# Will this change to a Trainium2 kernel pass its check?

The kernel runs 3 model parts in a row (starcoder3, gmlpb, pe) on the 8 cores of one Trainium2 chip. It is written with Tile and Bass and kept as a source tree under src/, which a build step joins into one file. The check builds it, runs it in the instruction-level simulator with the race detector on, and compares the outputs with a reference. The source before the change passes.

## The change

~~~diff
--- a/src/gmlp/plan.py
+++ b/src/gmlp/plan.py
@@ -16,7 +16,7 @@
     s.gate, s.gpT = d.take("gate", [64, 8, 192]), d.take("gpT", [128, 12, 64])
     s.gs = [d.take(f"gs{b}", [128, 192]) for b in (0, 1)]
     s.bs = [d.take(f"bs{b}", [128, 192]) for b in (0, 1)]
-    s.rows_a, s.rows_c = d.take("rows_a", [128, 1024]), d.take("rows_c", [128, 1024])
+    s.rows_a, s.rows_c = d.take("rows_a", [128, 1024]), region(s, "D", 28672).take("rows_c", [128, 1024])
     s.y1 = d.take("y1", [64, 512])
     s.gsm = d.take("gsm", [128, 48], F32)
     s.bin_rows, s.bout_rows = [s.rows_a, s.rows_c], [s.rows_a[96:97, :512], s.rows_a[96:97, 512:]]
--- a/src/main.py
+++ b/src/main.py
@@ -4,7 +4,6 @@
 def input_shard_spec():
     s, p = "starcoder3_", "pe_"
     spec = {s + n: (None, _8) for n in ("w_q", "w_o", "w_up")}
-    spec |= {s + n: (None, "core_a") for n in ("w_k", "w_v")}
     spec |= {s + n: ("core_a",) for n in ("b_k", "b_v")}
     spec |= {s + n: (_8,) for n in ("b_q", "b_o", "g_m", "b_m", "b_up")}
     spec[s + "w_down"] = (_8, None)
--- a/src/pe/order.py
+++ b/src/pe/order.py
@@ -37,11 +37,14 @@
     out.normalise(s, B(3))
     fill(s, 99)
     s.m["down_over"] = [(s.pe, s.pe.n)]
+    for j in (3, 4, 5):
+        down.send_group2(s, j)
     mlp.up(s, B(1, 2, 3))
-    down.pull(s, 2, 0, 5)
     out.send_residual(s)
+    for j in (3, 4):
+        down.own_block(s, j, B(0), s.dve)
     mlp.down(s, B(4, 5, 6, 7))
-    down.own(s, 2, 0, 5)
+    down.own_block(s, 5, B(0), s.dve)
     down.send_rows(s, 2)
     mlp.own(s, B(1, 2))
 
--- a/src/schedule.py
+++ b/src/schedule.py
@@ -15,7 +15,8 @@
     with ExitStack() as stack:
         s = State(tc, ins, stack)
         s.banks = Banks(s.arena)
-        s.pid = {"sp": tc.nc.sync.partition_id(), "pool": tc.nc.gpsimd.partition_id()}
+        nc = tc.nc
+        s.pid = {n: e.partition_id() for n, e in (("sp", nc.sync), ("pool", nc.gpsimd), ("dve", nc.vector), ("act", nc.scalar))}
         place(s)
         done = {}
         with tc.tile_critical(name="all", done=done):
--- a/src/star/attend.py
+++ b/src/star/attend.py
@@ -19,7 +19,7 @@
     r0, nb = span(t)
     n, pe = nb * 128, s.pe
     b, ps = ring.take(pe)
-    need = [s.m["qk", p, j] for p in range(1 if t < 3 else 2) for j in (0, 2 + h)]
+    need = [s.m["qk", p, j] for p in range(1 if t < 3 else 2) for j in (None, h)]
     pe.wait(*need, s.m["diag"], s.m["edge"], s.m["ident"])
     pe.e.matmul(ps[:, :n], lhsT=s.q[:, h, t * 128 : (t + 1) * 128], rhs=s.k[:, r0 * 128 : r0 * 128 + n], start=True, stop=False)
     if t >= 3:
--- a/src/star/config.py
+++ b/src/star/config.py
@@ -4,5 +4,5 @@
 SCALE = 0.088388348
 A, B = (0, 384), (384, 256)
 PASSES = (A, B)
-CHUNKS = ((0, 1), (1, 2), (3, 2))
+CHUNKS = ((0, 3), (3, 2))
 
--- a/src/star/down.py
+++ b/src/star/down.py
@@ -1,3 +1,4 @@
+from src.common.fold import fold
 from src.common.kit import ALU, rows
 from src.common.plan import region
 from src.star.config import N, CHUNKS, TILES, D
@@ -9,8 +10,9 @@
     s.bd80 = region(s, "E").take("bd80", [80, D])
     s.part = [region(s, "E", 10240).take("part0", [128, TILES, 512]), one, e.take("part2", [128, TILES, 1536])]
     at = 25600
-    s.red = [region(s, "E", at).take("red0", [80, 512]), region(s, "E", at + 1024).take("red1", [80, 1024]), e.take("red2", [80, 1536])]
+    s.red = [region(s, "E", at).take("red0", [80, 512]), region(s, "E", at + 1024).take("red1", [80, 1024])]
     s.y0 = region(s, "C").take("y0", [80, D])
+    s.got = region(s, "D").take("got", [80, 8, 1536])
     s.all0 = [s.nc.dram_tensor(f"all0_{g}", [640, 512 * n], s.y0.dtype) for g, (_, n) in enumerate(GROUPS)]
 def load(s, after):
     s.m["bd80"] = s.stream.load(s.bd80, s.ins[N + "b_down"].partition_broadcast(80), after)
@@ -54,6 +56,18 @@
     mark = s.dve.mark(s.dve.e.tensor_tensor(s.y0[p, js], s.red[g][p], x[p, js], ALU.add))
     s.m.setdefault(("y0", g), []).append(mark)
     s.m.setdefault("red_free", []).append(mark)
+def send_group2(s, j):
+    at = slice(512 * (j - 3), 512 * (j - 2))
+    marks = [m for (jj, _), m in s.m["partial", 2].items() if jj == j]
+    s.m["got", j] = s.exchange.scatter(f"dn{j}", s.got[:, :, at], s.part[2][:, :, at], "R (S p) i f -> S (i p) R f", marks)
+def own_block(s, j, ring, clock):
+    js = slice(j * 512, (j + 1) * 512)
+    res = (s.c["ident"][:80, :80], s.x2s.rearrange("p R f -> p (R f)")[:, js], s.m["x2b"])
+    b, ps, mark = fold(s, s.got[:, :, 512 * (j - 3) : 512 * (j - 2)], 80, s.m["got", j], ring, [res])
+    clock.wait(mark)
+    done = clock.mark(clock.e.copy(s.y0[:, js], ps) if clock is s.act else clock.e.tensor_copy(s.y0[:, js], ps))
+    ring.give(b, done)
+    s.m.setdefault(("y0", 2), []).append(done)
 def send_rows(s, g):
     f, w = GROUPS[g]
     out = s.all0[g][:, :].rearrange("(i s p) f -> s i p f", s=8, p=16)
--- a/src/star/first.py
+++ b/src/star/first.py
@@ -8,32 +8,33 @@
     f, b, d = region(s, "F"), region(s, "B"), region(s, "D")
     s.x = Ring([f.take(f"xin{i}", [128, D]) for i in range(3)])
     s.xn = Ring([f.take(f"xn{i}", [128, 1024]) for i in range(3)])
-    s.wq, s.wk, s.wv = (b.take(n, [128, 24, w]) for n, w in (("wq", 384), ("wk", 128), ("wv", 128)))
+    s.wq = b.take("wq", [128, 24, 384])
+    s.wkv = s.early.take("wkv", [128, 24, 4, 128])
     s.hT = (d.take("hTa", [128, 24, 384]), d.take("hTb", [128, 24, 256]))
     s.x80 = region(s, "D", 18432).take("x80", [80, D])
     s.ln_small = s.early.take("ln_small", [80, 48], F32)
     s.ln_all = s.early.take("ln_all", [128, TILES, 2], F32)
 def load_first(s):
     s.m["x"], s.x_read = {}, {}
-    s.m["wq"], s.m["wk"], s.m["wv"] = [], [], []
+    s.m["wq"], s.m["wkv"] = [], []
     x = s.ins[N + "x"]
     s.m["x80"] = [s.stream.load(s.x80[16 * i : 16 * i + 16, :], x[s.ds(s.pid["sp"] * 16 + 128 * i, 16), :]) for i in range(TILES)]
+    s.act.wait(*s.m["x80"])
     for t in range(3):
         count = Count(s.tc, f"x_tile{t}")
         s.m["x"][t] = count.add(s.act.e.dma_start(out=s.x.slots[t], in_=x[t * 128 : (t + 1) * 128, :]), 16)
-    _load_w(s, 0)
 def load_rest(s):
     s.sp.wait(s.m["ln_all"])
+    _load_w(s, 0)
     _load_w(s, 1)
     for t in (3, 4):
         s.m["x"][t] = s.stream.load(s.x.slots[t % 3], s.ins[N + "x"][t * 128 : (t + 1) * 128, :], s.x_read[t - 3])
         _load_w(s, t - 1)
 def _load_w(s, g):
     k = slice(6 * g, 6 * g + 6)
-    for n, w in (("wk", s.wk), ("wv", s.wv), ("wq", s.wq)):
-        s.m[n] += [s.stream.load(w[:, k], rows(s.ins[N + "w_" + n[1]])[:, k])] * 6
-def _load_x(s, t):
-    s.m["x"][t] = s.stream.load(s.x.slots[t % 3], s.ins[N + "x"][t * 128 : (t + 1) * 128, :], s.x_read.get(t - 3, ()))
+    marks = [s.stream.load(s.wkv[:, k, 2 * i : 2 * i + 2, :], rows(s.ins[N + w])[:, k].rearrange("p k (g c) -> p k g c", g=2)) for i, w in enumerate(("w_k", "w_v"))]
+    s.m["wkv"] += [marks] * 6
+    s.m["wq"] += [s.stream.load(s.wq[:, k], rows(s.ins[N + "w_q"])[:, k])] * 6
 def stats(s):
     dve, act, sm = s.dve, s.act, s.ln_small
     dve.wait(s.m["x80"])
--- a/src/star/order.py
+++ b/src/star/order.py
@@ -23,8 +23,10 @@
         first.finish(s, t)
     first.load_rest(s)
     first.gain(s, 0)
-    accs = [B(j).take(s.pe) for j in range(5)]
+    accs = [B(j).take(s.pe) for j in range(4)]
     for k in range(24):
+        if k % 6 == 0:
+            qkv.own_weights(s, k // 6)
         qkv.chunk(s, 0, k, accs)
         if k == 3:
             first.finish(s, 3)
@@ -32,22 +34,27 @@
             first.finish(s, 4)
     s.m["rows_gone"] = [(s.dve, s.dve.n), (s.pe, s.pe.n)]
     first.gain(s, 1, 4)
+    qkv.send_kv(s, 0, *accs[3], B(3))
+    for j in range(3):
+        qkv.evacuate(s, 0, j, *accs[j], B(j))
+        qkv.rotate(s, 0, j, s.turn_ring)
+    accs = B(0, 1)
+    s.score_ring, s.flip_ring, s.mix_ring = B(2, 3, 4), B(5, 6), B(7)
+    qkv.send_kv(s, 1, *qkv.block(s, 1, None, accs), accs)
     out.load(s, s.pid["sp"])
-    up.load(s, [s.m["tables"], s.m["ln_read"], *s.m["rows_gone"], (s.act, s.act.n)])
-    for j in range(5):
-        qkv.evacuate(s, 0, j, *accs[j], B(j))
-        if j != 1:
-            qkv.rotate(s, 0, j, s.turn_ring)
-    qkv.turn_v(s, (0, 1, 2), s.turn_ring)
-    s.score_ring, s.flip_ring, s.mix_ring = B(2, 3, 4), B(5, 6), B(7)
-    accs, units = B(0, 1), _units(s)
-    for j in range(5):
+    up.load(s, [s.m["tables"], s.m["ln_read"], *s.m["rows_gone"], s.m["acc", 0, 2], s.m["kv", 1]])
+    qkv.receive_kv(s, 0)
+    qkv.rotate(s, 0, None, s.flip_ring)
+    qkv.turn_v(s, (0, 1, 2), s.flip_ring)
+    units = _units(s)
+    for j in range(3):
         acc = qkv.block(s, 1, j, accs)
         qkv.evacuate(s, 1, j, *acc, accs)
-        if j != 1:
-            qkv.rotate(s, 1, j, s.flip_ring)
-        for _ in range(2 if j < 4 else 1):
+        qkv.rotate(s, 1, j, s.flip_ring)
+        for _ in range(3):
             next(units)
+    qkv.receive_kv(s, 1)
+    qkv.rotate(s, 1, None, s.flip_ring)
     qkv.turn_v(s, (3, 4), s.flip_ring)
     s.attention = units
 def _small_loads(s):
@@ -84,23 +91,21 @@
     norm2.turn(s, 3, s.flip_ring)
     norm2.normalise(s, 4)
     up.block(s, 0, 1, ring)
-    up.block(s, 0, 2, ring)
     norm2.turn(s, 4, s.flip_ring)
-    for m in range(3, 6):
+    down.send_residual(s)
+    for m in range(2, 6):
         up.block(s, 0, m, ring)
-    down.send_residual(s)
-    down.load(s, [s.m["h2", 4], *s.m["mixall_read"], *(s.m["acc", 1, j] for j in range(5))])
+    down.load(s, [s.m["h2", 4], *s.m["mixall_read"], *(s.m["acc", 1, j] for j in range(3)), s.m["vT", 1], s.m["kv_read", 1]])
     gplan.load_first(s, attention_over)
     down.add_bias(s)
+    s.down_ring = B(5, 6, 7, 0)
     for m in range(6):
         up.block(s, 1, m, ring)
-    s.down_ring = B(5, 6, 7, 0)
-    for t in range(3):
-        down.partial(s, 0, t, s.down_ring, (s.dve, s.act)[t % 2])
-    down.signal(s, 0, 0, 3)
-    for m in range(6):
-        up.block(s, 2, m, ring)
-        if m == 1:
+        if m == 2:
+            for t in range(3):
+                down.partial(s, 0, t, s.down_ring, (s.dve, s.act)[t % 2])
+            down.signal(s, 0, 0, 3)
+        if m == 3:
             down.pull(s, 0, 0, 3)
     up_over = [(s.pe, s.pe.n), (s.act, s.act.n)]
     down.partial(s, 0, 3, s.down_ring, s.dve)
@@ -116,7 +121,6 @@
         if j is None:
             return
         down.partial(s, j, t, s.down_ring, s.act)
-        if (j, t) in ((0, 4), (2, 4), (5, 4)):
-            g = {0: 0, 2: 1, 5: 2}[j]
-            down.signal(s, g, 4 if g == 0 else 0, 1 if g == 0 else 5)
+        if (j, t) in ((0, 4), (2, 4)):
+            down.signal(s, *((0, 4, 1) if j == 0 else (1, 0, 5)))
 
--- a/src/star/qkv.py
+++ b/src/star/qkv.py
@@ -5,7 +5,6 @@
 from src.common.plan import region
 from src.common.vectors import col
 from src.star.config import N, SCALE, T, PASSES
-BLOCKS = [("wk", 0, "b_k", 1.0), ("wv", 0, "b_v", 1.0), ("wq", 0, "b_q", SCALE), ("wq", 1, "b_q", SCALE), ("wq", 2, "b_q", SCALE)]
 def place(s):
     g = s.g
     s.q, s.k, s.vT, s.v = (g.take(n, sh) for n, sh in (("q", [128, 3, T]), ("k", [128, T]), ("vT", [128, T]), ("v", [128, 5, 128])))
@@ -13,42 +12,71 @@
     s.rope_s = Ring([g.take(f"rope_s{i}", [128, 384]) for i in range(4)])
     s.rope_a, s.rope_b = (Ring([g.take(f"rope_{n}{i}", [128, 384]) for i in range(2)]) for n in "ab")
     s.x2s = region(s, "G", at).take("x2s", [80, 8, 384])
+    c = region(s, "B", 18432)
+    s.wkv_own = c.take("wkv_own", [128, 24, 4, 16])
+    s.kv_own = [c.take(f"kv_own{p}", [128, n // 2]) for p, (_, n) in enumerate(PASSES)]
+    s.kv_all = [c.take(f"kv_all{p}", [128, 8, n // 2]) for p, (_, n) in enumerate(PASSES)]
+def own_weights(s, g):
+    k = slice(6 * g, 6 * g + 6)
+    s.dve.wait(*s.m["wkv"][6 * g])
+    s.m["wkv_own"] = [*s.m.get("wkv_own", []), *[s.dve.mark(s.dve.e.tensor_copy(s.wkv_own[:, k], s.wkv[:, k, :, s.ds(s.pid["dve"] * 16, 16)]))] * 6]
+def _kv(s, p, k, ps):
+    n = PASSES[p][1] // 2
+    w = s.wkv_own[:, k].rearrange("p a c -> p (a c)")
+    for h in range(2):
+        last = s.pe.e.matmul(ps[64 * h : 64 * h + 64, :n], lhsT=w, rhs=s.hT[p][:, k, h * n : (h + 1) * n], start=k == 0, stop=k == 23)
+    return last
 def chunk(s, p, k, accs):
     pe = s.pe
-    pe.wait(s.m["h", p][k], s.m["wq"][k], s.m["wk"][k], s.m["wv"][k])
+    pe.wait(s.m["h", p][k], s.m["wkv_own"][k], s.m["wq"][k])
     n = PASSES[p][1]
-    for j, (w, b, _, _) in enumerate(BLOCKS):
-        ins = pe.e.matmul(accs[j][1][:, :n], lhsT=getattr(s, w)[:, k, b * 128 : (b + 1) * 128], rhs=s.hT[p][:, k], start=k == 0, stop=k == 23)
+    last = _kv(s, p, k, accs[3][1])
+    if k == 23:
+        s.m["kv", p] = pe.mark(last)
+    for j in range(3):
+        last = pe.e.matmul(accs[j][1][:, :n], lhsT=s.wq[:, k, j * 128 : (j + 1) * 128], rhs=s.hT[p][:, k], start=k == 0, stop=k == 23)
         if k == 23:
-            s.m["acc", p, j] = pe.mark(ins)
+            s.m["acc", p, j] = pe.mark(last)
 def block(s, p, j, ring):
-    pe, (w, b, _, _) = s.pe, BLOCKS[j]
+    pe = s.pe
     n = PASSES[p][1]
     i, ps = ring.take(pe)
     for k in range(24):
         pe.wait(s.m["h", p][k])
-        ins = pe.e.matmul(ps[:, :n], lhsT=getattr(s, w)[:, k, b * 128 : (b + 1) * 128], rhs=s.hT[p][:, k], start=k == 0, stop=k == 23)
-    s.m["acc", p, j] = pe.mark(ins)
+        if j is None:
+            last = _kv(s, p, k, ps)
+        else:
+            last = pe.e.matmul(ps[:, :n], lhsT=s.wq[:, k, j * 128 : (j + 1) * 128], rhs=s.hT[p][:, k], start=k == 0, stop=k == 23)
+    s.m[("kv", p) if j is None else ("acc", p, j)] = pe.mark(last)
     return i, ps
+def send_kv(s, p, i, ps, ring):
+    n = PASSES[p][1] // 2
+    s.dve.wait(s.m["kv", p])
+    mark = s.dve.mark(s.dve.e.tensor_copy(s.kv_own[p], ps[:, :n]))
+    ring.give(i, mark)
+    s.m["kv_all", p] = s.exchange.gather(f"kv{p}", s.kv_all[p], s.kv_own[p], "R (b p) t -> S (R p) b t", [mark], p=16)
+    s.m["kv_read", p] = s.exchange.read
+def receive_kv(s, p):
+    act, (t0, n) = s.act, PASSES[p]
+    act.wait(s.m["kv_all", p], s.m["vec"])
+    every = s.kv_all[p].rearrange("p (h v g) t -> p h v g t", h=2, v=2)
+    group = s.ds(s.pid["act"] // 4, 1)
+    slot, k = s.rope_s.take(act)
+    cut = lambda ap: ap.rearrange("p (h t) -> p h t", h=2)
+    mark = act.mark(act.e.activation(cut(k[:, :n]), every[:, :, 0, group].squeeze(2), ACT.Identity, bias=col(s, N + "b_k"), scale=1.0))
+    s.m["raw_qk", p, None] = (slot, k, mark)
+    s.m["vT", p] = act.mark(act.e.activation(cut(s.vT[:, t0 : t0 + n]), every[:, :, 1, group].squeeze(2), ACT.Identity, bias=col(s, N + "b_v"), scale=1.0))
 def evacuate(s, p, j, i, ps, ring):
-    _, blk, bias, scale = BLOCKS[j]
-    t0, n = PASSES[p]
-    act = s.act
+    n, act = PASSES[p][1], s.act
     act.wait(s.m["acc", p, j], s.m["vec"])
-    if j == 1:
-        s.m["vT", p] = act.mark(act.e.activation(s.vT[:, t0 : t0 + n], ps[:, :n], ACT.Identity, bias=col(s, N + bias), scale=1.0))
-        ring.give(i, s.m["vT", p])
-        return
     slot, q = s.rope_s.take(act)
-    bias = s.bq_scaled[:, blk : blk + 1] if j >= 2 else col(s, N + bias)
-    mark = act.mark(act.e.activation(q[:, :n], ps[:, :n], ACT.Identity, bias=bias, scale=scale))
+    mark = act.mark(act.e.activation(q[:, :n], ps[:, :n], ACT.Identity, bias=s.bq_scaled[:, j : j + 1], scale=SCALE))
     ring.give(i, mark)
     s.m["raw_qk", p, j] = (slot, q, mark)
 def rotate(s, p, j, ring):
     slot, q, mark = s.m["raw_qk", p, j]
-    blk = BLOCKS[j][1]
     t0, n = PASSES[p]
-    out = s.k[:, t0 : t0 + n] if j == 0 else s.q[:, blk, t0 : t0 + n]
+    out = s.k[:, t0 : t0 + n] if j is None else s.q[:, j, t0 : t0 + n]
     turned = rope.apply(s, s.c["rot_half"], s.m["rot_half"], q[:, :n], mark, s.cos[:, t0 : t0 + n], s.sin[:, t0 : t0 + n], s.m["tables"], out, ring, [s.rope_a, s.rope_b])
     s.rope_s.give(slot, turned)
     s.m["qk", p, j] = turned
~~~

## Review

This first look asks which files make up src/, so that the places, exchanges and loads that the change touches can be followed.

~~~text
$ wc -l src/*
    1 src/NAME
  206 src/build.py
   33 src/common/arena.py
   21 src/common/banks.py
   41 src/common/clock.py
   26 src/common/consts.py
   62 src/common/exchange.py
   10 src/common/fold.py
    7 src/common/kit.py
   41 src/common/norm.py
   14 src/common/plan.py
   40 src/common/rope.py
   40 src/common/softmax.py
   19 src/common/state.py
   20 src/common/stream.py
   34 src/common/vectors.py
    2 src/gmlp/config.py
   56 src/gmlp/enter.py
   60 src/gmlp/gate.py
   35 src/gmlp/order.py
   45 src/gmlp/plan.py
   17 src/gmlp/pos.py
   18 src/main.py
   34 src/pe/attend.py
    5 src/pe/config.py
   37 src/pe/enter.py
   45 src/pe/mlp.py
   46 src/pe/order.py
   42 src/pe/out.py
   48 src/pe/plan.py
   41 src/pe/qkv.py
   64 src/schedule.py
   60 src/star/attend.py
    7 src/star/config.py
   60 src/star/down.py
   80 src/star/first.py
   41 src/star/norm2.py
  121 src/star/order.py
   37 src/star/out.py
   70 src/star/qkv.py
   23 src/star/up.py
 1709 total
~~~

The list showed 41 files in src/, with src/common/exchange.py at 62 lines. This look asks how scatter and gather in src/common/exchange.py wait, count and signal.

~~~text
$ cat -n src/common/exchange.py | sed -n '1,62p'
1	from concourse.replica_groups import CoreAddress, get_dma_mask_from_physical, logical_to_physical_core_id
2	from src.common.clock import Count
3	from src.common.kit import ALU
4	ALL = [list(range(8))]
5	LANES = 6
6	ROOT_TOTAL = 96
7	class Exchange:
8	    def __init__(self, tc, pool):
9	        self.tc, self.pool, self.n = tc, pool, 0
10	        self.lanes = [Count(tc, f"sent{i}") for i in range(LANES)]
11	        self.last, self.reads = [None] * LANES, []
12	    def _lane(self):
13	        i = self.n % LANES
14	        self.n += 1
15	        self.pool.wait(self.last[i])
16	        return i, self.lanes[i]
17	    def _send(self, name, out, in_, after, sizes, **form):
18	        arrived = Count(self.tc, "x_" + name)
19	        barrier = {} if self.n else dict(bir_kernel_barrier=ALL)
20	        i, lane = self._lane()
21	        self.pool.wait(*after)
22	        self.pool.e.remote_dma_broadcast_einops(out, in_, arrived.sem, lane.sem, sizes=sizes or None, **form, **barrier)
23	        self.last[i] = self.read = lane.expect(self.pool.e.remote_dma_broadcast_local_sem_inc)
24	        return arrived.expect(16)
25	    def signal(self, name, after=()):
26	        arrived = Count(self.tc, "x_" + name)
27	        i, lane = self._lane()
28	        self.pool.wait(*after)
29	        ins = self.pool.e.remote_sem_update_broadcast(arrived.sem, lane.sem).ins
30	        self.last[i] = lane.expect(ins.local_sem_inc())
31	        return arrived.expect(ins.remote_sem_inc())
32	    def pull(self, name, out, in_, pattern, ready, **sizes):
33	        read = Count(self.tc, "x_" + name)
34	        i, lane = self._lane()
35	        self.pool.wait(ready)
36	        ins = self.pool.e.remote_dma_broadcast_einops(out, in_, read.sem, lane.sem, reduce=pattern, op=ALU.add, sizes=sizes or None).ins
37	        self.last[i] = lane.expect(self.pool.e.remote_dma_broadcast_local_sem_inc)
38	        self.reads.append(read.expect(ins.remote_sem_inc()))
39	        return self.last[i], self.reads[-1]
40	    def gather(self, name, out, in_, pattern, after=(), **sizes):
41	        return self._send(name, out, in_, after, sizes, repeat=pattern)
42	    def scatter(self, name, out, in_, pattern, after=(), **sizes):
43	        return self._send(name, out, in_, after, sizes, rearrange=pattern)
44	    def to_root(self, name, out_of, in_, after=()):
45	        arrived = Count(self.tc, "x_" + name)
46	        i, lane = self._lane()
47	        self.pool.wait(*after)
48	        engines = {}
49	        for arm in self.pool.e.switch_core_id():
50	            rank = arm.logical % 8
51	            phys = logical_to_physical_core_id(arm.logical - rank, arm.node_id_4)
52	            root, mask = CoreAddress.from_physical(phys), get_dma_mask_from_physical(arm.pa.phys, phys)
53	            assert engines.setdefault(rank, mask) == mask
54	            self.pool.e.remote_dma(out_of(rank), in_, arrived.sem, lane.sem, root.pnc, root.rid, mask)
55	            n = 16 - mask.bit_count()
56	            if n:
57	                self.pool.e.nop().then_inc(lane.sem, n)
58	            if rank:
59	                self.pool.e.nop().then_inc(arrived.sem, ROOT_TOTAL)
60	        assert sum(m.bit_count() for m in engines.values()) == ROOT_TOTAL
61	        self.last[i] = self.read = lane.expect(16)
62	        return arrived.expect(ROOT_TOTAL)
~~~

src/common/exchange.py showed that a send waits for its lane and its after list on the pool engine, counts arrivals to 16, and that the first send carries a barrier. The list showed src/star/order.py at 121 lines. This look asks which work follows line 80 there.

~~~text
$ cat -n src/star/order.py | sed -n '80,121p'
80	    s.m["mixall_read"] = [(s.pe, s.pe.n)]
81	    attention_over = [(s.pe, s.pe.n), (s.dve, s.dve.n), (s.act, s.act.n), (s.pool, s.pool.n), *s.m["mix_read"]]
82	    ring = B(2, 3, 4)
83	    up.block(s, 0, 0, ring)
84	    norm2.turn(s, 3, s.flip_ring)
85	    norm2.normalise(s, 4)
86	    up.block(s, 0, 1, ring)
87	    up.block(s, 0, 2, ring)
88	    norm2.turn(s, 4, s.flip_ring)
89	    for m in range(3, 6):
90	        up.block(s, 0, m, ring)
91	    down.send_residual(s)
92	    down.load(s, [s.m["h2", 4], *s.m["mixall_read"], *(s.m["acc", 1, j] for j in range(5))])
93	    gplan.load_first(s, attention_over)
94	    down.add_bias(s)
95	    for m in range(6):
96	        up.block(s, 1, m, ring)
97	    s.down_ring = B(5, 6, 7, 0)
98	    for t in range(3):
99	        down.partial(s, 0, t, s.down_ring, (s.dve, s.act)[t % 2])
100	    down.signal(s, 0, 0, 3)
101	    for m in range(6):
102	        up.block(s, 2, m, ring)
103	        if m == 1:
104	            down.pull(s, 0, 0, 3)
105	    up_over = [(s.pe, s.pe.n), (s.act, s.act.n)]
106	    down.partial(s, 0, 3, s.down_ring, s.dve)
107	    down.signal(s, 0, 3, 1)
108	    down.pull(s, 0, 3, 1)
109	    gplan.load_second(s, up_over, s.m["sum", 0])
110	    eplan.load_early(s, up_over)
111	    down.own(s, 0, 0, 4)
112	    s.bulk = iter([(0, 4)] + [(j, t) for j in range(1, 6) for t in range(5)])
113	def fill(s, n):
114	    for _ in range(n):
115	        j, t = next(s.bulk, (None, None))
116	        if j is None:
117	            return
118	        down.partial(s, j, t, s.down_ring, s.act)
119	        if (j, t) in ((0, 4), (2, 4), (5, 4)):
120	            g = {0: 0, 2: 1, 5: 2}[j]
121	            down.signal(s, g, 4 if g == 0 else 0, 1 if g == 0 else 5)
~~~

This look asks how src/star/down.py places red, y0 and part, and which writer each has.

~~~text
$ cat -n src/star/down.py | sed -n '1,60p'
1	from src.common.kit import ALU, rows
2	from src.common.plan import region
3	from src.star.config import N, CHUNKS, TILES, D
4	GROUPS = ((0, 1), (1, 2), (3, 3))
5	def place(s):
6	    s.wd = region(s, "B").take("wd", [128, 6, D])
7	    e = region(s, "E")
8	    one = e.take("part1", [128, TILES, 1024])
9	    s.bd80 = region(s, "E").take("bd80", [80, D])
10	    s.part = [region(s, "E", 10240).take("part0", [128, TILES, 512]), one, e.take("part2", [128, TILES, 1536])]
11	    at = 25600
12	    s.red = [region(s, "E", at).take("red0", [80, 512]), region(s, "E", at + 1024).take("red1", [80, 1024]), e.take("red2", [80, 1536])]
13	    s.y0 = region(s, "C").take("y0", [80, D])
14	    s.all0 = [s.nc.dram_tensor(f"all0_{g}", [640, 512 * n], s.y0.dtype) for g, (_, n) in enumerate(GROUPS)]
15	def load(s, after):
16	    s.m["bd80"] = s.stream.load(s.bd80, s.ins[N + "b_down"].partition_broadcast(80), after)
17	    s.m["wd"] = s.stream.slices(s.wd, rows(s.ins[N + "w_down"]), 1)
18	def send_residual(s):
19	    s.m["x2s"] = s.exchange.scatter("x2", s.x2s, s.x2, "R (S p) i f -> S (i p) R f", [s.m["x2", t] for t in range(TILES)])
20	    s.m["residual_sent"] = s.exchange.read
21	def add_bias(s):
22	    x = s.x2s.rearrange("p R f -> p (R f)")
23	    s.dve.wait(s.m["x2s"], s.m["bd80"])
24	    s.m["x2b"] = s.dve.mark(s.dve.e.tensor_tensor(x, x, s.bd80, ALU.add))
25	def partial(s, j, t, ring, clock):
26	    pe = s.pe
27	    g = next(i for i, (f, n) in enumerate(GROUPS) if f <= j < f + n)
28	    at = 512 * (j - GROUPS[g][0])
29	    c = next(i for i, (f, n) in enumerate(CHUNKS) if f <= t < f + n)
30	    b, ps = ring.take(pe)
31	    pe.wait(s.m["hid", c])
32	    for k in range(6):
33	        pe.wait(s.m["wd"][k])
34	        last = pe.e.matmul(ps, lhsT=s.hid[:, k, t * 128 : (t + 1) * 128], rhs=s.wd[:, k, j * 512 : (j + 1) * 512], start=k == 0, stop=k == 5)
35	    done = pe.mark(last)
36	    over = (s.m["mixall_read"], s.m.get("x2b"), s.m.get(("part_read", 0)) if g == 2 else None)
37	    clock.wait(done, *over)
38	    out = s.part[g][:, t, at : at + 512]
39	    mark = clock.mark(clock.e.copy(out, ps) if clock is s.act else clock.e.tensor_copy(out, ps))
40	    ring.give(b, mark)
41	    s.m.setdefault(("partial", g), {})[j, t] = mark
42	def signal(s, g, t0, n):
43	    s.m["ready", g, t0] = s.exchange.signal(f"rdy{g}_{t0}", [m for (_, t), m in s.m["partial", g].items() if t0 <= t < t0 + n])
44	def pull(s, g, t0, n):
45	    s.pool.wait(*s.m["mixall_read"], *s.m.get("red_free", []))
46	    done, read = s.exchange.pull(f"dn{g}_{t0}", s.red[g][16 * t0 : 16 * (t0 + n)], s.part[g][:, t0 : t0 + n], "R (S p) i f -> S (i p) f", s.m["ready", g, t0])
47	    s.m.setdefault(("sum", g), []).append(done)
48	    s.m.setdefault(("part_read", g), []).append(read)
49	def own(s, g, t0, n):
50	    f, w = GROUPS[g]
51	    p, js = slice(16 * t0, 16 * (t0 + n)), slice(f * 512, (f + w) * 512)
52	    s.dve.wait(s.m["sum", g], s.m["x2b"])
53	    x = s.x2s.rearrange("p R f -> p (R f)")
54	    mark = s.dve.mark(s.dve.e.tensor_tensor(s.y0[p, js], s.red[g][p], x[p, js], ALU.add))
55	    s.m.setdefault(("y0", g), []).append(mark)
56	    s.m.setdefault("red_free", []).append(mark)
57	def send_rows(s, g):
58	    f, w = GROUPS[g]
59	    out = s.all0[g][:, :].rearrange("(i s p) f -> s i p f", s=8, p=16)
60	    s.m["all0", g] = s.exchange.to_root(f"y0_{g}", lambda rank: out[rank], s.y0[:, f * 512 : (f + w) * 512], s.m["y0", g])
~~~

src/schedule.py is the file that sets s.pid and calls place in the change. This look asks in which order the plans are placed and how the star, pe and gmlp phases follow each other.

~~~text
$ cat -n src/schedule.py | sed -n '1,64p'
1	from contextlib import ExitStack
2	from src.common import consts, vectors
3	from src.common.banks import Banks
4	from src.common.clock import Ring
5	from src.common.kit import F32
6	from src.common.plan import region
7	from src.common.state import State
8	from src.gmlp import order as gmlp
9	from src.gmlp import plan as gplan
10	from src.pe import order as pe
11	from src.pe import plan as eplan
12	from src.star import attend, down, first, norm2, out, qkv, up
13	from src.star import order as star
14	def run(tc, ins, outs):
15	    with ExitStack() as stack:
16	        s = State(tc, ins, stack)
17	        s.banks = Banks(s.arena)
18	        s.pid = {"sp": tc.nc.sync.partition_id(), "pool": tc.nc.gpsimd.partition_id()}
19	        place(s)
20	        done = {}
21	        with tc.tile_critical(name="all", done=done):
22	            star.front(s)
23	            star.back(s)
24	            gmlp.run(s)
25	            pe.run(s)
26	            finish(s, done)
27	        with tc.If(s.pid["sp"] == 0):
28	            store(tc.nc, s, outs)
29	def place(s):
30	    g = s.g = region(s, "G")
31	    consts.place(s, g)
32	    vectors.place(s, g)
33	    s.cos, s.sin = g.take("cos", [128, 640]), g.take("sin", [128, 640])
34	    s.eps, s.bq_scaled = g.take("eps", [128, 1], F32), g.take("bq_scaled", [128, 3], F32)
35	    early = s.early = region(s, "A")
36	    s.wide = Ring([early.take(f"wide{i}", [128, 5, 128]) for i in range(2)])
37	    s.raw_tables = [early.take(n + "_raw", [128, 5, 64]) for n in ("cos", "sin")]
38	    first.place(s)
39	    out.place(s)
40	    norm2.place(s)
41	    s.q_byte = g.at_ - g.first
42	    qkv.place(s)
43	    up.place(s)
44	    attend.place(s)
45	    down.place(s)
46	    gplan.place(s)
47	    eplan.place(s)
48	def finish(s, done):
49	    s.pool.wait(*s.exchange.last, *s.exchange.reads)
50	    s.pool.mark(s.pool.e.nop())
51	    shown = {"all2": s.all2, "out1": s.out1, **{("all0", g): t for g, t in enumerate(s.all0)}}
52	    for key, t in shown.items():
53	        count, n = s.m[key]
54	        done[count.sem, n] = [t[:, :]]
55	    rest = [t[:] for t in s.arena.placed]
56	    for e in (s.pe, s.act, s.dve, s.pool):
57	        done[e.sem, e.n] = []
58	    done[s.act.sem, s.act.n] = rest + [b[:] for b in s.arena.banks]
59	def store(nc, s, outs):
60	    for g, (f, n) in enumerate(down.GROUPS):
61	        nc.sync.dma_start(out=outs[0][:, f * 512 : (f + n) * 512], in_=s.all0[g][:, :])
62	        if g == 0:
63	            nc.sync.dma_start(out=outs[1], in_=s.out1[:, :])
64	    nc.sync.dma_start(out=outs[2], in_=s.all2[:, :])
~~~

The change calls region with a name and an offset. This look asks how src/common/plan.py turns those into places and how large each region is.

~~~text
$ cat -n src/common/plan.py | sed -n '1,14p'
1	from src.common.arena import Region
2	from src.common.kit import KB
3	SPANS = {
4	    "G": (0, 30),
5	    "A": (30, 66),
6	    "B": (66, 102),
7	    "C": (102, 120),
8	    "D": (120, 150),
9	    "E": (150, 180),
10	    "F": (180, 206),
11	}
12	def region(s, span, first=0, last=None):
13	    a, b = SPANS[span]
14	    return Region(s.arena, a * KB + first, a * KB + last if last else b * KB)
~~~

src/schedule.py showed gmlp.run placed after star.back. This look asks what src/gmlp/plan.py places in D and E, so that rows_c and got can be set against their neighbours.

~~~text
$ cat -n src/gmlp/plan.py | sed -n '1,45p'
1	from src.common.kit import BF, F32, rows
2	from src.common.plan import region
3	from src.gmlp.config import N
4	def place(s):
5	    f, c, a = region(s, "F"), region(s, "C", 6144), region(s, "A")
6	    s.win = [f.take("win0", [128, 4, 3072]), a.take("win1", [128, 4, 3072])]
7	    s.wout = [c.take("wout0", [128, 12, 512]), a.take("wout1", [128, 12, 512])]
8	    d = region(s, "D")
9	    s.wpos_raw = d.take("wpos_raw", [128, 4, 512])
10	    old = region(s, "G", s.xown_byte)
11	    s.posT = [old.take(f"posT{b}", [128, 4, 512]) for b in (0, 1)]
12	    s.gX = d.take("gX", [64, 512], F32)
13	    s.gxn, s.ghT = d.take("gxn", [64, 512]), d.take("ghT", [128, 4, 64])
14	    s.uv = d.take("uv", [128, 1536])
15	    s.sv, s.mixed = d.take("sv", [128, 4, 192]), d.take("mixed", [128, 4, 192])
16	    s.gate, s.gpT = d.take("gate", [64, 8, 192]), d.take("gpT", [128, 12, 64])
17	    s.gs = [d.take(f"gs{b}", [128, 192]) for b in (0, 1)]
18	    s.bs = [d.take(f"bs{b}", [128, 192]) for b in (0, 1)]
19	    s.rows_a, s.rows_c = d.take("rows_a", [128, 1024]), d.take("rows_c", [128, 1024])
20	    s.y1 = d.take("y1", [64, 512])
21	    s.gsm = d.take("gsm", [128, 48], F32)
22	    s.bin_rows, s.bout_rows = [s.rows_a, s.rows_c], [s.rows_a[96:97, :512], s.rows_a[96:97, 512:]]
23	def load_first(s, after):
24	    st, ins = s.stream, s.ins
25	    s.m["win", 0] = st.slices(s.win[0], rows(ins[N + "w_in0"]), 1, after)
26	    s.m["wout", 0] = st.slices(s.wout[0], rows(ins[N + "w_out0"]), 6)
27	def _rows(s, out, b):
28	    return [s.stream.load(out[32 * i : 32 * i + 1, :], b[i * 1024 : (i + 1) * 1024].unsqueeze(0)) for i in range(3)]
29	def load_second(s, up_over, quiet):
30	    st, ins = s.stream, s.ins
31	    s.sp.wait(*up_over)
32	    s.m["bin", 0] = _rows(s, s.rows_a, ins[N + "b_in0"])
33	    s.sp.wait(*quiet)
34	    s.m["wpos", 0] = st.load(s.wpos_raw, rows(ins[N + "w_pos0"]))
35	    s.m["bout"] = [st.load(s.bout_rows[b], ins[N + f"b_out{b}"].unsqueeze(0)) for b in (0, 1)]
36	    s.m["gsbs"] = []
37	    for b in (0, 1):
38	        s.m["gsbs"] += [st.load(s.gs[b], ins[N + f"g_s{b}"].partition_broadcast(128)), st.load(s.bs[b], ins[N + f"b_s{b}"].partition_broadcast(128))]
39	def load_block1(s, after):
40	    s.m["win", 1] = s.stream.slices(s.win[1], rows(s.ins[N + "w_in1"]), 1, after)
41	    s.m["bin", 1] = _rows(s, s.rows_c, s.ins[N + "b_in1"])
42	def load_pos1(s):
43	    s.m["wpos", 1] = s.stream.load(s.wpos_raw, rows(s.ins[N + "w_pos1"]), s.m["pos_turned", 0])
44	def load_wout1(s, after):
45	    s.m["wout", 1] = s.stream.slices(s.wout[1], rows(s.ins[N + "w_out1"]), 6, after)
~~~

The gmlp tiles in D other than rows_c take 23232 bytes in src/gmlp/plan.py; with the change they all lie below rows_c. This look asks what src/pe/plan.py places and loads, since own_block runs inside the pe phase.

~~~text
$ cat -n src/pe/plan.py | sed -n '1,48p'
1	from src.common import softmax
2	from src.common.clock import Ring
3	from src.common.kit import F32, rows
4	from src.common.plan import region
5	from src.pe.config import N, T, D, TILES
6	def place(s):
7	    f, a, c, b = region(s, "F"), region(s, "A"), region(s, "C", 6144), region(s, "B")
8	    s.ew = {n: f.take("e" + n, [128, k, m]) for n, k, m in (("w_k", 8, 128), ("w_q", 8, 128), ("w_v", 8, 128), ("w_o", 8, 128), ("w_up", 8, 512), ("w_down", 4, D))}
9	    s.all1 = c.take("all1", [128, 4, 512])
10	    s.emixall = c.take("emixall", [128, 8, T])
11	    s.els = c.take("els", [128, 128])
12	    s.ehT, s.eh2, s.ex2s = a.take("ehT", [128, 8, T]), a.take("eh2", [128, 8, T]), a.take("ex2s", [48, 8, 128])
13	    s.eq, s.ek, s.evT = (a.take(n, [128, T]) for n in ("eq", "ek", "evT"))
14	    s.ev = a.take("ev", [128, TILES, 128])
15	    s.exn = Ring([a.take(f"exn{i}", [128, 512]) for i in range(2)])
16	    s.epT = Ring([a.take(f"epT{i}", [128, TILES, T]) for i in range(2)])
17	    s.e_soft = softmax.rings(a, "esm", T)
18	    s.emix, s.ehown = a.take("emix", [128, T]), a.take("ehown", [128, T])
19	    s.ex2, s.exown = a.take("ex2", [128, TILES, 128]), a.take("exown", [128, TILES, 128])
20	    s.ehid = a.take("ehid", [128, 4, T])
21	    s.ehn = Ring([a.take(f"ehn{i}", [128, 128]) for i in range(2)])
22	    s.ejunk = a.take("ejunk", [128, 128])
23	    s.epart, s.egot, s.y2 = b.take("epart", [128, TILES, D]), b.take("egot", [128, 8, D]), b.take("y2", [48, D])
24	    s.elm = region(s, "E", 28672).take("elm", [48, D])
25	    s.ebo = region(s, "F", 24 * 1024 + 1536).take("ebo", [1, 128])
26	    s.all2 = s.nc.dram_tensor("all2", [T, D], s.y2.dtype)
27	    s.out1 = s.nc.dram_tensor("out1", [512, 512], s.y2.dtype)
28	    g = region(s, "G", 2304, 4864)
29	    s.ecos, s.esin = g.take("ecos", [128, T]), g.take("esin", [128, T])
30	    s.eraw = [g.take(f"eraw{i}", [128, TILES, 32]) for i in range(2)]
31	    q = region(s, "G", s.xown_byte, s.xown_byte + 4096)
32	    r = region(s, "G", s.xown_byte + 8192, s.q_byte)
33	    s.ewide = Ring([r.take("ewide0", [128, TILES, 128])])
34	    s.e_rope = [Ring([x.take(f"erope_{n}{i}", [128, T]) for i in range(2)]) for n, x in zip("sab", (q, q, r))]
35	    s.est, s.egot_st, s.etot = q.take("est", [128, TILES, 2], F32), q.take("egot_st", [128, 8, TILES, 2], F32), q.take("etot", [128, TILES, 2], F32)
36	    s.esmall, s.eln = q.take("esmall", [128, 4, TILES], F32), q.take("eln", [128, TILES, 8], F32)
37	def load_early(s, after):
38	    st, ins = s.stream, s.ins
39	    s.m["etab"] = [st.load(r, ins[N + n].rearrange("(t p) w -> p t w", p=128), after) for n, r in zip(("cos", "sin"), s.eraw)]
40	    s.m["ebo"] = st.load(s.ebo, ins[N + "b_o"].unsqueeze(0))
41	    s.m["ebd"] = st.load(s.rows_c[96:97, :], ins[N + "b_down"].unsqueeze(0))
42	def load(s, after):
43	    for n in s.ew:
44	        s.m["e", n] = s.stream.slices(s.ew[n], rows(s.ins[N + n]), 8, after)
45	    s.m["els"] = s.stream.load(s.els, s.ins[N + "ls_a"].partition_broadcast(128))
46	    s.m["elm"] = s.stream.load(s.elm, s.ins[N + "ls_m"].partition_broadcast(48), s.m["mixall_read"])
47	def store_y1(s):
48	    s.m["out1"] = s.stream.load(s.out1[:, :].rearrange("(i p) f -> p i f", p=128), s.all1, [s.m["all1"]])
~~~

The change adds sends and own_block calls in src/pe/order.py. This look asks what stands before and after them there on each engine and ring.

~~~text
$ cat -n src/pe/order.py | sed -n '1,46p'
1	from src.common import consts
2	from src.pe import attend, enter, mlp, out, plan, qkv
3	from src.star import down
4	from src.star.order import fill
5	def run(s):
6	    B = s.banks.ring
7	    consts.build_late(s)
8	    qkv.tables(s, B(1, 2))
9	    fill(s, 4)
10	    enter.own_columns(s, s.pid["pool"])
11	    plan.store_y1(s)
12	    enter.normalise(s, [B(i) for i in (1, 2, 3, 4)])
13	    down.pull(s, 1, 0, 5)
14	    big, small = B(1, 2), B(3, 4)
15	    for n in ("w_k", "w_q", "w_v"):
16	        qkv.evacuate(s, n, qkv.block(s, n, big), big, small)
17	    qkv.turn_v(s, small)
18	    sr, tr, mr = B(1, 2), B(3, 4), B(5)
19	    for u in range(9):
20	        if u < 6:
21	            attend.scores(s, u, sr)
22	            attend.soften(s, u, sr)
23	        if u in (5, 8):
24	            attend.product(s, (u - 5) // 3, mr)
25	        if 2 <= u < 8:
26	            attend.turn(s, u - 2, tr)
27	        if u in (1, 3, 5, 7):
28	            fill(s, 1)
29	    attend.send(s)
30	    down.own(s, 1, 0, 5)
31	    down.send_rows(s, 1)
32	    fill(s, 3)
33	    for t in range(3):
34	        out.tile(s, t, B(1, 2))
35	    out.send_stats(s)
36	    fill(s, 4)
37	    out.normalise(s, B(3))
38	    fill(s, 99)
39	    s.m["down_over"] = [(s.pe, s.pe.n)]
40	    mlp.up(s, B(1, 2, 3))
41	    down.pull(s, 2, 0, 5)
42	    out.send_residual(s)
43	    mlp.down(s, B(4, 5, 6, 7))
44	    down.own(s, 2, 0, 5)
45	    down.send_rows(s, 2)
46	    mlp.own(s, B(1, 2))
~~~

The gmlp phase runs between star.back and pe.run. This look asks what src/gmlp/order.py orders and where fill is called.

~~~text
$ cat -n src/gmlp/order.py | sed -n '1,35p'
1	from src.gmlp import enter, gate, plan, pos
2	from src.pe import plan as eplan
3	from src.star import down
4	from src.star.order import fill
5	def run(s):
6	    ring, big = s.banks.ring(1, 2), s.banks.ring(3, 4)
7	    x, ready = s.y0[:64, :512], s.m["y0", 0]
8	    plan.load_block1(s, [(s.pe, s.pe.n)])
9	    for b in (0, 1):
10	        enter.norm_in(s, b, x, ready)
11	        fill(s, 2)
12	        enter.turn(s, b, ring)
13	        enter.project(s, b, big)
14	        if b == 0:
15	            win0_over = (s.pe, s.pe.n)
16	            pos.turn(s, 0, ring, s.act)
17	            plan.load_pos1(s)
18	            down.pull(s, 0, 4, 1)
19	        enter.send_side(s, b)
20	        if b == 0:
21	            down.own(s, 0, 4, 1)
22	        fill(s, 2 if b == 0 else 4)
23	        gate.mix(s, b, big)
24	        if b == 0:
25	            pos.turn(s, 1, ring, s.act)
26	            plan.load_wout1(s, [s.m["gate"]])
27	        fill(s, 1 if b == 0 else 2)
28	        out = (s.gX, s.y1)[b]
29	        ready = [gate.leave(s, b, ring, x, out)]
30	        if b == 0:
31	            down.send_rows(s, 0)
32	            eplan.load(s, [win0_over, (s.pe, s.pe.n)])
33	        x = out
34	    gate.send(s, ready[0])
35	    s.m["block1_over"] = [(s.pe, s.pe.n), (s.dve, s.dve.n), (s.act, s.act.n)]
~~~

This look asks what src/pe/mlp.py waits for and which banks and tiles its up, down and own use around the new own_block calls.

~~~text
$ cat -n src/pe/mlp.py | sed -n '1,45p'
1	from src.common.fold import fold
2	from src.common.kit import ALU, ACT
3	from src.common.vectors import col
4	from src.pe.config import N, T, D, TILES
5	def up(s, ring):
6	    pe, act = s.pe, s.act
7	    for m in range(4):
8	        b, ps = ring.take(pe)
9	        pe.wait(s.m["e", "w_up"], s.m["eh2"])
10	        for k in range(8):
11	            last = pe.e.matmul(ps[:, :T], lhsT=s.ew["w_up"][:, k, m * 128 : (m + 1) * 128], rhs=s.eh2[:, k], start=k == 0, stop=k == 7)
12	        done = pe.mark(last)
13	        act.wait(done)
14	        mark = act.mark(act.e.activation(s.ehid[:, m], ps[:, :T], ACT.Gelu_apprx_tanh, bias=col(s, N + "b_up", m), scale=1.0))
15	        ring.give(b, mark)
16	    s.m["ehid"] = mark
17	def down(s, ring):
18	    pe, marks = s.pe, []
19	    for j in range(2):
20	        for t in range(TILES):
21	            b, ps = ring.take(pe)
22	            pe.wait(s.m["e", "w_down"], s.m["ehid"])
23	            for k in range(4):
24	                last = pe.e.matmul(ps, lhsT=s.ehid[:, k, t * 128 : (t + 1) * 128], rhs=s.ew["w_down"][:, k, j * 512 : (j + 1) * 512], start=k == 0, stop=k == 3)
25	            done = pe.mark(last)
26	            clock = s.dve if t % 2 else s.act
27	            clock.wait(done, *s.m["down_over"])
28	            out = s.epart[:, t, j * 512 : (j + 1) * 512]
29	            mark = clock.mark(clock.e.copy(out, ps) if clock is s.act else clock.e.tensor_copy(out, ps))
30	            ring.give(b, mark)
31	            marks.append(mark)
32	        s.m["egot", j] = s.exchange.scatter(f"edn{j}", s.egot[:48, :, j * 512 : (j + 1) * 512], s.epart[:, :, j * 512 : (j + 1) * 512], "R (S p) i f -> S (i p) R f", marks)
33	def own(s, ring):
34	    dve, marks = s.dve, []
35	    for j in range(2):
36	        js = slice(512 * j, 512 * j + 512)
37	        bias = (s.c["ones"][96:97, :48], s.rows_c[96:97, js], s.m["ebd"])
38	        b, ps, mark = fold(s, s.egot[:48, :, js], 48, s.m["egot", j], ring, [bias])
39	        dve.wait(mark, s.m["elm"], s.m["ex2s"], *s.m["down_over"])
40	        m = dve.mark(dve.e.tensor_tensor(s.y2[:, js], ps, s.elm[:, js], ALU.mult))
41	        ring.give(b, m)
42	        dve.wait(m)
43	        marks.append(dve.mark(dve.e.tensor_tensor(s.y2[:, js], s.y2[:, js], s.ex2s.rearrange("p R f -> p (R f)")[:, js], ALU.add)))
44	    out = s.all2[:, :].rearrange("(i s p) f -> s i p f", s=8, p=16)
45	    s.m["all2"] = s.exchange.to_root("y2", lambda rank: out[rank], s.y2, marks)
~~~

The pull of group 2 that made pool wait for every core before the edn scatters into B is gone. This look asks whether src/pe/out.py orders the eh2 gather and the stats after the fills on the PE.

~~~text
$ cat -n src/pe/out.py | sed -n '1,42p'
1	from src.common import norm
2	from src.common.banks import half
3	from src.common.kit import ALU, ACT
4	from src.common.vectors import col
5	from src.pe.config import N, T, D, TILES
6	def tile(s, t, ring):
7	    pe, dve, act = s.pe, s.dve, s.act
8	    b, ps = ring.take(pe)
9	    o = ps[:, :128]
10	    pe.wait(s.m["ebo"], s.m["e", "w_o"])
11	    pe.e.matmul(o, lhsT=s.c["ones"][0:1, :], rhs=s.ebo, start=True, stop=False)
12	    pe.wait(s.m["emixall"])
13	    for k in range(8):
14	        last = pe.e.matmul(o, lhsT=s.emixall[:, k, t * 128 : (t + 1) * 128], rhs=s.ew["w_o"][:, k], start=False, stop=k == 7)
15	    done = pe.mark(last)
16	    slot, d = s.ehn.take(dve)
17	    dve.wait(done, s.m["els"], s.m["exown"])
18	    m = dve.mark(dve.e.tensor_tensor(d, o, s.els, ALU.mult))
19	    ring.give(b, m)
20	    dve.wait(m)
21	    x2 = dve.mark(dve.e.scalar_tensor_tensor(s.ex2[:, t], d, 1.0, s.exown[:, t], ALU.mult, ALU.add, accum_out=s.est[:, t, 0:1]))
22	    s.ehn.give(slot, x2)
23	    act.wait(x2, s.m.get(("ex2", t - 1)))
24	    s.m["ex2", t] = act.mark(act.e.activation(s.ejunk, s.ex2[:, t], ACT.Square, accum_out=s.est[:, t, 1:2]))
25	def send_stats(s):
26	    s.m["est"] = s.exchange.gather("est", s.egot_st, s.est, "R p i t -> S p R i t", [s.m["ex2", t] for t in range(TILES)])
27	def send_residual(s):
28	    s.m["ex2s"] = s.exchange.scatter("ex2", s.ex2s, s.ex2, "R (S p) i f -> S (i p) R f", [s.m["ex2", t] for t in range(TILES)])
29	def normalise(s, ring):
30	    dve, pe = s.dve, s.pe
31	    norm.finish(s, s.egot_st, s.etot, s.esmall, TILES, D, s.m["est"])
32	    b, ps = ring.take(pe)
33	    for t in range(TILES):
34	        slot, hn = s.ehn.take(dve)
35	        mark = dve.mark(dve.e.tensor_scalar(hn, s.ex2[:, t], s.etot[:, t, 0:1], s.esmall[:, 1, t : t + 1], ALU.subtract, ALU.mult))
36	        pe.wait(mark)
37	        done = pe.mark(pe.e.transpose(half(ps)[:, t * 128 : (t + 1) * 128], hn, s.c["ident"]))
38	        s.ehn.give(slot, done)
39	    dve.wait(done)
40	    mark = dve.mark(dve.e.tensor_scalar(s.ehown, half(ps)[:, :T], col(s, N + "g_m"), col(s, N + "b_m"), ALU.mult, ALU.add))
41	    ring.give(b, mark)
42	    s.m["eh2"] = s.exchange.gather("eh", s.eh2, s.ehown, "R p t -> S p R t", [mark])
~~~

src/pe/out.py showed that the eh2 gather follows the PE transposes of normalise, hence the matmuls on the PE of the fills before it.

## Verdict

1. The change splits K/V columns over cores, merges two h2 chunks and replaces the pull of group 2 by scatters.
2. got covers D 0 to 24576, over gmlp tiles ending at 23232; rows_c moves to 28672 to 30720. Normalise waits for est from every core, sent after gmlp, before pool sends dn3.
3. The weightiest risk: the removed pull held pool until every core had finished with wd, under egot. The fills before normalise total 13 in gmlp and 4+4+3+4 in pe, over 26 blocks, so they end before normalise; its transposes follow them on PE, the eh2 gather follows the transposes, and mlp.up waits for eh2.
4. The x2s early scatter still waits for each x2. Bank 0 is credited before own_block.

Forecast: passes.

## The check

~~~text
tile_stack_starcoder3_gmlpb_pe.py: 39 modules, 1593 lines
Relative error of output 0 in the simulator: 5.282e-03
Relative error of output 1 in the simulator: 7.833e-03
Relative error of output 2 in the simulator: 8.509e-03
1 passed
~~~

## What the pass rests on

The changed kernel passed with relative errors up to 8.509e-03, so no hazard fired. The next run is to find out what the check reports when the gather of kv_own1 no longer waits for the DVE copy that send_kv makes from the split K/V accumulator.

In send_kv the list [mark] makes the pool engine wait for the DVE copy into kv_own before the gather reads it. For pass 1 no other pool wait that was read orders that pair: gain on pool waits for raw and vec marks made before the block, while the copy waits for kv 1, set by the PE after 24 later steps. Without it each core likely sends kv_own1 before it is written, so the check should report an uninitialized read of kv_own1 or a RaceCondition on it.

~~~diff
--- a/src/star/qkv.py
+++ b/src/star/qkv.py
@@ -54,7 +54,7 @@
     s.dve.wait(s.m["kv", p])
     mark = s.dve.mark(s.dve.e.tensor_copy(s.kv_own[p], ps[:, :n]))
     ring.give(i, mark)
-    s.m["kv_all", p] = s.exchange.gather(f"kv{p}", s.kv_all[p], s.kv_own[p], "R (b p) t -> S (R p) b t", [mark], p=16)
+    s.m["kv_all", p] = s.exchange.gather(f"kv{p}", s.kv_all[p], s.kv_own[p], "R (b p) t -> S (R p) b t", [mark] if p == 0 else [], p=16)
     s.m["kv_read", p] = s.exchange.read
 def receive_kv(s, p):
     act, (t0, n) = s.act, PASSES[p]
~~~

The build should succeed and the run should fail at the gather of kv1: most likely a read of uninitialized kv_own1 by the pool engine's send, otherwise a RaceCondition between that read and the DVE copy.

~~~text
tile_stack_starcoder3_gmlpb_pe.py: 39 modules, 1593 lines
E   concourse.bass_interp.WorkerFailure: Worker process crashed during simulation: 1 (exit code 1), 2 (exit code 1), 3 (exit code 1), 4 (exit code 1), 5 (exit code 1), 6 (exit code 1), 7 (exit code 1), 8 (exit code 1)
E   Worker 1 raised RuntimeError: Attempt to read data for sbuf tensor timed_kernel/kv_own1_171 (id: 76) accessed memory that's uninitialized [len(self.mem_ids) = 193]
E   caused by RuntimeError: in instruction I-969: OpDebugInfo(OpDebugInfoData { op_name: None, tensorizer_id: None, filename: Some("tile_stack_starcoder3_gmlpb_pe.py"), lineno: Some(146), bass_funcname: Some("common_exchange__Exchange._send"), kernel_name: Some("test_tile_stack_starcoder3_gmlpb_pe:timed_kernel"), 
E   (The other workers' errors are in this exception's `raised`, and on stderr.)
1 failed
~~~

## Why

In src/star/qkv.py, send_kv hands the gather of kv_own the mark of the DVE copy, and Exchange._send makes the pool engine wait for it before the send. The changed kernel passed with that wait in both passes. With the list emptied for pass 1 alone, worker 1 stopped in _send on an uninitialized read of kv_own1. The runs isolate this one wait; they do not isolate the placement of got and rows_c in D, the scatters of group 2, or the order of wd before egot once the pull is gone. The gather of kv_own1 held with the mark of its DVE copy and failed without it; the eh2 gather, before the change and in the version that passed, likewise gets the mark of the DVE write of ehown.

Read before the verdict: src/common/exchange.py:1-62, src/star/order.py:80-121, src/star/down.py:1-60, src/schedule.py:1-64, src/common/plan.py:1-14, src/gmlp/plan.py:1-45, src/pe/plan.py:1-48, src/pe/order.py:1-46, src/gmlp/order.py:1-35, src/pe/mlp.py:1-45, src/pe/out.py:1-42.
